# Will this change to a Trainium2 kernel pass its check?

The kernel runs 3 model parts in a row (falcon3, mt5d, qwen306) on the 8 cores of one Trainium2 chip. It is written with Tile and Bass and kept as a source tree under src/, which a build step joins into one file. The check builds it, runs it in the instruction-level simulator with the race detector on, and compares the outputs with a reference. The source before the change passes.

## The change

~~~diff
--- a/src/common/arena.py
+++ b/src/common/arena.py
@@ -14,8 +14,10 @@
         self.base = -(-nc._sbuf_addr_for_side(None) // 32) * 32
         self.slab = nc.alloc_sbuf_tensor("slab", [128, self.total], mybir.dt.uint8)
         self.taken, self.constants = [], set()
-        self.bank = [nc.alloc_psum_tensor(f"bank{i}", [128, 512], F32) for i in range(8)]
-        self.tensors = {b.name: b for b in self.bank}
+        psum = [nc.alloc_psum_tensor(f"banks{i}", [128, 1024], F32) for i in range(4)]
+        self.tensors = {t.name: t for t in psum}
+        self.pair = [t[:] for t in psum]
+        self.bank = [t[:, 512 * h:512 * h + 512] for t in psum for h in range(2)]
     def place(self, name, shape, dtype, at, live):
         end = at + row_bytes(shape, dtype)
         assert at % 32 == 0 and end <= self.total, (name, at, end)
--- a/src/common/kernel.py
+++ b/src/common/kernel.py
@@ -17,7 +17,7 @@
         self.pe, self.act, self.dve, self.pool = (Engine(line) for line in (self.P, self.A, self.V, self.G))
         self.sp = nc.sync
         self.arena = Arena(nc)
-        self.bank = self.arena.bank
+        self.bank, self.pair = self.arena.bank, self.arena.pair
         self.w = Stream(self)
         self.batch = [Batch(self, f"c{i}", line) for i, line in enumerate((self.A, self.A, self.G))]
         self.y0_all = nc.dram_tensor("y0_all", [256, 2048], BF16)
--- a/src/mt5d/cross.py
+++ b/src/mt5d/cross.py
@@ -4,7 +4,7 @@
 from src.mt5d import attention, out
 from src.mt5d.config import DIM, GROUPS, HALVES, OWN, SCALE
 PARTS = (((0, 1), 0, 6), ((2, 3), 0, 6), ((4, 5), 0, 6), (tuple(range(6)), 6, 2))
-BANKS = (0, 1, 2, 7)
+BANKS = (0, 2, 4, 7)
 R, MINUS = 12, 14
 def part(i):
     tiles, core, n = PARTS[i]
@@ -50,27 +50,24 @@
     p = k.m
     for head, token, n, row in GROUPS[g]:
         half = slice(64 * head, 64 * head + 64)
-        for bank, lo, hi in ((g, 0, 512), (3 + g, 512, 640)):
-            mm = k.pe.matmul(k.bank[bank][row:row + n, 0:hi - lo], p.qk[half, 0, token:token + n], p.ck[half, lo:hi], start=True, stop=True)
+        for lo, hi in ((0, 512), (512, 640)):
+            mm = k.pe.matmul(k.pair[g][row:row + n, lo:hi], p.qk[half, 0, token:token + n], p.ck[half, lo:hi], start=True, stop=True)
     return k.P.up(mm)
 def reduced(k, g, full):
-    p = k.m
     k.V.wait(full)
-    k.dve.reduce_max(p.small[:, g:g + 1], k.bank[g][:], X)
-    return k.V.up(k.dve.reduce_max(p.small[:, 3 + g:4 + g], k.bank[3 + g][:, 0:128], X))
+    return k.V.up(k.dve.reduce_max(k.m.small[:, g:g + 1], k.pair[g][:, 0:640], X))
 def shifted(k, g, last, factor):
     p = k.m
-    m, m2, r, minus = (p.small[:, i:i + 1] for i in (g, 3 + g, R + g // 2, MINUS + g // 2))
+    m, r, minus = (p.small[:, i:i + 1] for i in (g, R + g // 2, MINUS + g // 2))
     if g != 1:
         k.V.wait(factor)
         last = k.V.up(k.dve.tensor_scalar(minus, r, -1.0, None, ALU.mult))
     k.V.wait(last)
-    return k.V.up(k.dve.scalar_tensor_tensor(m, m, m2, minus, ALU.max, ALU.mult))
+    return k.V.up(k.dve.tensor_tensor(m, m, minus, ALU.mult))
 def exps(k, g, ready):
     p = k.m
     m, scale = (p.small[:, i:i + 1] for i in (g, R + g // 2))
-    softmax.exps(k, p.cp[g][:, 0:512], k.bank[g][:], m, scale, ready)
-    return softmax.exps(k, p.cp[g][:, 512:640], k.bank[3 + g][:, 0:128], m, scale, ready)
+    return softmax.exps(k, p.cp[g][:], k.pair[g][:, 0:640], m, scale, ready)
 def run(k):
     p = k.m
     mix, w = p.mix_all, p.wo
@@ -116,7 +113,7 @@
     ready.append(shifted(k, 2, reduced(k, 2, full[2]), second))
     own(k, kept)
     done = [exps(k, g, ready[g]) for g in range(3)]
-    turn = lambda g: attention.turned(k, p.cp[g], p.cpT[g], [(g, 0, k.V, k.dve.tensor_copy)] + [(3 + g, 2, k.A, k.act.copy)] * (g == 2), done[g])
+    turn = lambda g: attention.turned(k, p.cp[g], p.cpT[g], [(2 * g, 0, k.V, k.dve.tensor_copy)] + [(2 * g + 1, 2, k.A, k.act.copy)] * (g == 2), done[g])
     weigh = lambda g: attention.weighed(k, g, p.cv, p.cpT[g], 640, turns[g])
     turns = [turn(0), turn(1)]
     k.P.wait(*p.cv_in)
--- a/src/qwen306/ffn.py
+++ b/src/qwen306/ffn.py
@@ -5,7 +5,7 @@
     b = k.bank[bank]
     k.P.wait(after, *loaded)
     k.A.wait(columns(k, b, w, src, 8, depth, 16))
-    k.A.up(k.act.copy(out[:], b[:, 0:128]))
+    return k.A.up(k.act.copy(out[:], b[:, 0:128]))
 def send(k, dst, src):
     k.x.gather(dst[:], src[:], "R p f -> S p R f")
 def total(k, parts_in, bank, out, x):
--- a/src/schedule.py
+++ b/src/schedule.py
@@ -183,6 +183,7 @@
     sum2_in = k.x.to_first(p.sum2[:], lambda r: p.sum2[:, r, :], p.part[1][:])
     with Section(k):
         m_reduce.run(k, (1, 4))
+        warm(k, 7, 5)
     y1_in = m_reduce.send(k)
     k.x.first_has(y0_in, sum2_in, y1_in)
     k.is_first = k.sp_rank == 0
~~~

## Review

The diff rewrites the cross-attention part in src/mt5d/cross.py: BANKS becomes (0, 2, 4, 7), and scores move to two-bank pairs. Which banks does each step of this file use, and which waits stand between their writers and readers?

~~~text
$ cat -n src/mt5d/cross.py | sed -n '1,80p'
1	from src.common import norms, softmax
2	from src.common.kernel import ACT, ALU, X, ds
3	from src.common.warm import warm
4	from src.mt5d import attention, out
5	from src.mt5d.config import DIM, GROUPS, HALVES, OWN, SCALE
6	PARTS = (((0, 1), 0, 6), ((2, 3), 0, 6), ((4, 5), 0, 6), (tuple(range(6)), 6, 2))
7	BANKS = (0, 1, 2, 7)
8	R, MINUS = 12, 14
9	def part(i):
10	    tiles, core, n = PARTS[i]
11	    return slice(tiles[0], tiles[-1] + 1), slice(24 * core, 24 * core + 24 * n)
12	def residual(k):
13	    for (tiles, core, n), bank in zip(PARTS, BANKS):
14	        for i in tiles:
15	            at = 24 * n * (i - tiles[0])
16	            mm = k.pe.matmul(k.bank[bank][:, at:at + 24 * n].rearrange("p (r n) -> p r n", r=n), k.c.ident[:],
17	                             k.m.h_all[:, core:core + n, 24 * i:24 * i + 24], start=i == tiles[0], stop=False, skip_group_check=True)
18	    k.P.up(mm)
19	def product_of(k, i):
20	    tiles, _, n = PARTS[i]
21	    return k.bank[BANKS[i]][:, 0:24 * n * len(tiles)].rearrange("p (i n) -> p i n", n=24 * n)
22	def stream(k, i, full):
23	    k.A.wait(full)
24	    return k.A.up(k.act.copy(k.m.xh[(slice(None), *part(i))], product_of(k, i)))
25	def keep(k, i, after):
26	    k.V.wait(after)
27	    return k.V.up(k.dve.tensor_copy(k.m.xs[(slice(None), *part(i))], product_of(k, i)))
28	def squares(k, i, h_in):
29	    at = (slice(None), *part(i))
30	    k.A.wait(h_in)
31	    return k.A.up(k.act.activation(k.m.xsq[at], k.m.xh[at], ACT.Square))
32	def own(k, after):
33	    k.G.wait(*after)
34	    k.m.x_in = k.G.up(k.pool.tensor_copy(k.m.x[:], k.m.xs[:, :, ds(k.rank * OWN, OWN)]))
35	def q(k, t, bank, tiles):
36	    p = k.m
37	    lo, n = HALVES[t]
38	    for j in tiles:
39	        mm = k.pe.matmul(bank[:, 0:n], p.wcq[:, j, :], p.xh[:, j, lo:lo + n], start=j == 0, stop=j == 5)
40	    return mm
41	def sums(k, t, bank, after):
42	    p = k.m
43	    lo, n = HALVES[t]
44	    k.P.wait(*after)
45	    for row in range(0, 128, n):
46	        for j in range(6):
47	            mm = k.pe.matmul(bank[row:row + n, 0:1], p.xsq[:, j, lo:lo + n], k.c.ones[:, 0:1], start=j == 0, stop=j == 5)
48	    return k.P.up(mm)
49	def scores(k, g):
50	    p = k.m
51	    for head, token, n, row in GROUPS[g]:
52	        half = slice(64 * head, 64 * head + 64)
53	        for bank, lo, hi in ((g, 0, 512), (3 + g, 512, 640)):
54	            mm = k.pe.matmul(k.bank[bank][row:row + n, 0:hi - lo], p.qk[half, 0, token:token + n], p.ck[half, lo:hi], start=True, stop=True)
55	    return k.P.up(mm)
56	def reduced(k, g, full):
57	    p = k.m
58	    k.V.wait(full)
59	    k.dve.reduce_max(p.small[:, g:g + 1], k.bank[g][:], X)
60	    return k.V.up(k.dve.reduce_max(p.small[:, 3 + g:4 + g], k.bank[3 + g][:, 0:128], X))
61	def shifted(k, g, last, factor):
62	    p = k.m
63	    m, m2, r, minus = (p.small[:, i:i + 1] for i in (g, 3 + g, R + g // 2, MINUS + g // 2))
64	    if g != 1:
65	        k.V.wait(factor)
66	        last = k.V.up(k.dve.tensor_scalar(minus, r, -1.0, None, ALU.mult))
67	    k.V.wait(last)
68	    return k.V.up(k.dve.scalar_tensor_tensor(m, m, m2, minus, ALU.max, ALU.mult))
69	def exps(k, g, ready):
70	    p = k.m
71	    m, scale = (p.small[:, i:i + 1] for i in (g, R + g // 2))
72	    softmax.exps(k, p.cp[g][:, 0:512], k.bank[g][:], m, scale, ready)
73	    return softmax.exps(k, p.cp[g][:, 512:640], k.bank[3 + g][:, 0:128], m, scale, ready)
74	def run(k):
75	    p = k.m
76	    mix, w = p.mix_all, p.wo
77	    product = lambda i, tiles, n: out.product(k, out.side_by_side(k.bank[BANKS[i]], n, PARTS[i][0][0]), w, mix, tiles, 24 * PARTS[i][1], n, first=False)
78	    k.P.wait(*p.w_in["wo"], *p.w_in["wcq"])
79	    full = [k.P.up(product(u, PARTS[u][0], 144)) for u in range(3)]
80	    p.mix_arrived = full[0]
~~~

Each part keeps its product in k.bank[BANKS[i]] (lines 13-21), read by stream and keep; old scores put group g in banks g and 3+g. Following run from line 80: what order do products, q, sums, scores and turned have, and which banks do q and sums take?

~~~text
$ cat -n src/mt5d/cross.py | sed -n '80,140p'
80	    p.mix_arrived = full[0]
81	    h_in, kept, sq = [], [], []
82	    for u in range(3):
83	        h_in.append(stream(k, u, full[u]))
84	        kept.append(keep(k, u, h_in[u]))
85	        if u < 2:
86	            sq.append(squares(k, u, h_in[u]))
87	    k.P.wait(h_in[1])
88	    q(k, 0, k.bank[6], range(4))
89	    product(3, (0, 1, 2), 48)
90	    k.P.wait(h_in[2])
91	    q_in = k.P.up(q(k, 0, k.bank[6], (4, 5)))
92	    full = k.P.up(product(3, (3, 4, 5), 48))
93	    sq.append(squares(k, 2, h_in[2]))
94	    k.A.wait(q_in)
95	    q_in = k.A.up(k.act.activation(p.qk[:, 0, 0:128], k.bank[6][:, 0:128], ACT.Copy, scale=SCALE))
96	    full = sums(k, 0, k.bank[5], sq), full
97	    h_in.append(stream(k, 3, full[1]))
98	    factor = norms.rsqrt(k, p.small[:, R:R + 1], k.bank[5][:, 0:1], DIM, full[0])
99	    late = squares(k, 3, h_in[3])
100	    kept.append(keep(k, 3, h_in[3]))
101	    k.P.wait(q_in, *kept[:2])
102	    full = [scores(k, 0), scores(k, 1)]
103	    warm(k, 6, 2)
104	    k.P.wait(kept[3])
105	    q_in = k.P.up(q(k, 1, k.bank[7], range(6)))
106	    last = [reduced(k, 0, full[0])]
107	    k.V.wait(q_in)
108	    q_in = k.V.up(k.dve.tensor_scalar(p.qk[:, 0, 128:192], k.bank[7][:, 0:64], SCALE, None, ALU.mult))
109	    ready = [shifted(k, 0, last[0], factor)]
110	    read, second = norms.power(k, p.small[:, R + 1:R + 2], k.bank[5][:, 0:1], DIM, sums(k, 1, k.bank[5], [late, factor]))
111	    warm(k, 6, 1)
112	    k.P.wait(q_in, read, kept[2])
113	    full.append(scores(k, 2))
114	    warm(k, 6, 2)
115	    ready.append(shifted(k, 1, reduced(k, 1, full[1]), factor))
116	    ready.append(shifted(k, 2, reduced(k, 2, full[2]), second))
117	    own(k, kept)
118	    done = [exps(k, g, ready[g]) for g in range(3)]
119	    turn = lambda g: attention.turned(k, p.cp[g], p.cpT[g], [(g, 0, k.V, k.dve.tensor_copy)] + [(3 + g, 2, k.A, k.act.copy)] * (g == 2), done[g])
120	    weigh = lambda g: attention.weighed(k, g, p.cv, p.cpT[g], 640, turns[g])
121	    turns = [turn(0), turn(1)]
122	    k.P.wait(*p.cv_in)
123	    weighs = [weigh(0)]
124	    turns.append(turn(2))
125	    weighs += [weigh(1), weigh(2)]
126	    for t in range(2):
127	        attention.divided(k, t, *weighs[t + 1])
~~~

Line 112 puts waits on kept[2] and the power read before scores 2, covering new banks 4 and 5; line 101 covers banks 0 and 2. Lines 74-127 do not show the banks of weighed. Where in src/mt5d are banks named?

~~~text
$ grep -rnE 'bank\[|\.bank\b|BANKS|\.residual\(|cross\.|warm\(|pair\b' src/mt5d
src/mt5d/reduce.py:6:    b = k.bank[banks[0]]
src/mt5d/reduce.py:9:    b = k.bank[banks[1]].bitcast(BF16)
src/mt5d/cross.py:7:BANKS = (0, 1, 2, 7)
src/mt5d/cross.py:13:    for (tiles, core, n), bank in zip(PARTS, BANKS):
src/mt5d/cross.py:16:            mm = k.pe.matmul(k.bank[bank][:, at:at + 24 * n].rearrange("p (r n) -> p r n", r=n), k.c.ident[:],
src/mt5d/cross.py:21:    return k.bank[BANKS[i]][:, 0:24 * n * len(tiles)].rearrange("p (i n) -> p i n", n=24 * n)
src/mt5d/cross.py:39:        mm = k.pe.matmul(bank[:, 0:n], p.wcq[:, j, :], p.xh[:, j, lo:lo + n], start=j == 0, stop=j == 5)
src/mt5d/cross.py:47:            mm = k.pe.matmul(bank[row:row + n, 0:1], p.xsq[:, j, lo:lo + n], k.c.ones[:, 0:1], start=j == 0, stop=j == 5)
src/mt5d/cross.py:54:            mm = k.pe.matmul(k.bank[bank][row:row + n, 0:hi - lo], p.qk[half, 0, token:token + n], p.ck[half, lo:hi], start=True, stop=True)
src/mt5d/cross.py:59:    k.dve.reduce_max(p.small[:, g:g + 1], k.bank[g][:], X)
src/mt5d/cross.py:60:    return k.V.up(k.dve.reduce_max(p.small[:, 3 + g:4 + g], k.bank[3 + g][:, 0:128], X))
src/mt5d/cross.py:72:    softmax.exps(k, p.cp[g][:, 0:512], k.bank[g][:], m, scale, ready)
src/mt5d/cross.py:73:    return softmax.exps(k, p.cp[g][:, 512:640], k.bank[3 + g][:, 0:128], m, scale, ready)
src/mt5d/cross.py:77:    product = lambda i, tiles, n: out.product(k, out.side_by_side(k.bank[BANKS[i]], n, PARTS[i][0][0]), w, mix, tiles, 24 * PARTS[i][1], n, first=False)
src/mt5d/cross.py:88:    q(k, 0, k.bank[6], range(4))
src/mt5d/cross.py:91:    q_in = k.P.up(q(k, 0, k.bank[6], (4, 5)))
src/mt5d/cross.py:95:    q_in = k.A.up(k.act.activation(p.qk[:, 0, 0:128], k.bank[6][:, 0:128], ACT.Copy, scale=SCALE))
src/mt5d/cross.py:96:    full = sums(k, 0, k.bank[5], sq), full
src/mt5d/cross.py:98:    factor = norms.rsqrt(k, p.small[:, R:R + 1], k.bank[5][:, 0:1], DIM, full[0])
src/mt5d/cross.py:103:    warm(k, 6, 2)
src/mt5d/cross.py:105:    q_in = k.P.up(q(k, 1, k.bank[7], range(6)))
src/mt5d/cross.py:108:    q_in = k.V.up(k.dve.tensor_scalar(p.qk[:, 0, 128:192], k.bank[7][:, 0:64], SCALE, None, ALU.mult))
src/mt5d/cross.py:110:    read, second = norms.power(k, p.small[:, R + 1:R + 2], k.bank[5][:, 0:1], DIM, sums(k, 1, k.bank[5], [late, factor]))
src/mt5d/cross.py:111:    warm(k, 6, 1)
src/mt5d/cross.py:114:    warm(k, 6, 2)
src/mt5d/memory.py:6:        b = k.bank[bank].bitcast(BF16)
src/mt5d/memory.py:18:        b = k.bank[bank]
src/mt5d/memory.py:24:    p, b = k.m, k.bank[bank]
src/mt5d/memory.py:35:    p.cv_in.append(line.up(copy(p.cv[:, lo:hi, :], k.bank[bank][:, 0:128 * (hi - lo)].rearrange("p (t n) -> p t n", n=128))))
src/mt5d/attention.py:7:HALF_BANKS = ((3, 7), (4, 6))
src/mt5d/attention.py:11:        k.pe.matmul(k.bank[3 + g][:, 0:128], c.ident[:], c.causal[:], start=True, stop=True)
src/mt5d/attention.py:13:        k.pe.matmul(k.bank[5][rows, 128:192], c.ident[rows, rows], c.causal[rows, rows], start=True, stop=True)
src/mt5d/attention.py:16:    b = k.bank[3 + g]
src/mt5d/attention.py:24:    rows = k.bank[3 + g][:, 0:KEYS[g]]
src/mt5d/attention.py:35:        b = k.bank[bank].bitcast(BF16)
src/mt5d/attention.py:44:    for bank, lhsT in zip(HALF_BANKS[g // 2], (lambda at, t, head: c.ones[at, 0:64], lambda at, t, head: v[at, t, 64 * head:64 * head + 64])):
src/mt5d/attention.py:48:                mm = k.pe.matmul(k.bank[bank][64 * head:64 * head + 64, token:token + n], lhsT(at, t, head), pT[at, t, row:row + n],
src/mt5d/attention.py:59:    warm(k, 2, 2)
src/mt5d/attention.py:68:    total, mix = (k.bank[i][:, lo:lo + n] for i in HALF_BANKS[t])
src/mt5d/ffn.py:7:        full = qkv.product(k, w[:, :, 128 * m:128 * m + 128], k.bank[m], 192 * i)
(52 lines in all)
~~~

Line 112 of src/mt5d/cross.py places waits before scores 2, but nothing read shows the order of calls around run. What stands before and after the cross run in src/schedule.py?

~~~text
$ cat -n src/schedule.py | sed -n '60,135p'
60	        for group in (2, 3):
61	            load.gate_up(k, group)
62	        load.down(k, 0, 4)
63	        k.w.depth = 6
64	        ffn.finish(k, lambda: tables(k, SILU))
65	        down.first(k)
66	        down.product(k, (4, 5))
67	        m_load.heads(k, lambda i: load.down(k, 1, 4, (i,)))
68	        k.w.hold(p.bank_free[0], p.bank_free[1])
69	        m_load.memory(k)
70	    down.send(k)
71	def mt5d(k):
72	    p = k.m
73	    with Section(k):
74	        qkv.gained(k, ("wq", "wk", "wv"), "mt5d_g_a")
75	        down.others(k, 6)
76	        down.product(k, (6,))
77	    with Section(k):
78	        tables(k, LN_EXP)
79	        p.norm.square(p.y0[:], reduce.add_up(k, 4))
80	        down.product(k, (8,), by_dve=True)
81	    qkv.send(k, p.y0)
82	    with Section(k):
83	        k.w.hold(p.norm.factors(k.bank[5]))
84	        m_load.cross_attention(k)
85	        m_load.paired(k, "gate", "w_gate")
86	        down.product(k, (7,))
87	    qkv.send_factors(k)
88	    with Section(k):
89	        memory.turn(k, range(5), (4, 5, 6, 7, 4))
90	    with Section(k):
91	        m_attention.run(k)
92	        k.w.hold(p.mix_in)
93	        k.w.depth = 1
94	        q_load.keys(k, 0, 2)
95	    mix = m_attention.send(k)
96	    with Section(k):
97	        qkv.gained(k, ("wcq",), "mt5d_g_c")
98	        cross.residual(k)
99	        memory.keys(k, (4, 5))
100	        memory.take_values(k, 6, 0, 4, memory.values(k, 6, 0, 4), k.A, k.act.copy)
101	        memory.take_values(k, 3, 4, 5, memory.values(k, 3, 4, 5), k.V, k.dve.tensor_copy)
102	        reduce.copy(k)
103	        q_attention.zeros(k)
104	        q_qkv.gains(k)
105	    k.x.arrive(mix, block=True)
106	    down.send_rest(k, 0, 144)
107	    with Section(k):
108	        cross.run(k)
109	        k.w.hold(p.mix_arrived)
110	        k.w.depth = 6
111	        m_load.head_rows(k, "co")
112	        q_load.keys(k, 2, 4)
113	        m_load.paired(k, "up", "w_up")
114	        load.down(k, 2, 4)
115	        q_load.keys(k, 4, 8)
116	        k.w.hold(*out.parts(k, "wco", (0, 1, 2, 5)))
117	        k.w.depth = 1
118	        q_load.values(k, 0, 1)
119	    out.send(k)
120	    with Section(k):
121	        k.turner.run(k, 6, (4, 6, 7))
122	        down.product(k, (9, 10, 11))
123	    with Section(k):
124	        out.take(k, 5, p.x[:])
125	        p.norm.begin(p.x[:], "mt5d_g_m", p.x_in, p.h)
126	        down.product(k, (12,), by_dve=True)
127	    qkv.send(k, p.h)
128	    with Section(k):
129	        k.w.hold(p.norm.factors(k.bank[6]))
130	        k.w.depth = 6
131	        m_load.plain(k, "down", "w_down")
132	        q_load.front(k, "q")
133	        q_load.front(k, "kv")
134	        tables(k, GELU)
135	        down.product(k, (13, 14))
~~~

attention.py line 7 gives weighed and divided banks 3, 7 and 4, 6. src/schedule.py lines 98-99 run cross.residual, which would now open a sum in bank 4, then memory.keys(k, (4, 5)). Which columns does keys write and read in bank 4, and with which start flag?

~~~text
$ cat -n src/mt5d/memory.py | sed -n '1,36p'
1	from src.common.arena import BF16
2	def turn(k, tiles, banks):
3	    p, c, free = k.m, k.c, {}
4	    k.P.wait(*p.w_in["mem"])
5	    for t, bank in zip(tiles, banks):
6	        b = k.bank[bank].bitcast(BF16)
7	        k.P.wait(free.get(bank))
8	        for j in range(6):
9	            full = k.pe.transpose(b[:, 128 * j:128 * j + 128], p.mem[:, t, j::6], c.ident[:])
10	        line, copy = (k.A, k.act.copy) if t % 2 else (k.V, k.dve.tensor_copy)
11	        line.wait(k.P.up(full))
12	        free[bank] = line.up(copy(p.memT[:, :, 128 * t:128 * t + 128], b[:, 0:768].rearrange("p (j n) -> p j n", j=6)))
13	        p.memT_in.append(free[bank])
14	def keys(k, banks):
15	    p = k.m
16	    k.P.wait(*p.memT_in, *p.w_in["wck"])
17	    for bank, lo, hi, line, copy in ((banks[0], 0, 512, k.V, k.dve.tensor_copy), (banks[1], 512, 640, k.A, k.act.copy)):
18	        b = k.bank[bank]
19	        for j in range(6):
20	            mm = k.pe.matmul(b[:, 0:hi - lo], p.wck[:, j, :], p.memT[:, j, lo:hi], start=j == 0, stop=j == 5)
21	        line.wait(k.P.up(mm))
22	        line.up(copy(p.ck[:, lo:hi], b[:, 0:hi - lo]))
23	def values(k, bank, lo, hi, at=0):
24	    p, b = k.m, k.bank[bank]
25	    k.P.wait(*p.memT_in, *p.w_in["wcv"])
26	    for t in range(lo, hi):
27	        c = at + 128 * (t - lo)
28	        for j in range(6):
29	            mm = k.pe.matmul(b[:, c:c + 128], p.memT[:, j, 128 * t:128 * t + 128], p.wcv[:, j, :], start=t == lo and j == 0, stop=j == 5,
30	                             skip_group_check=True)
31	    return k.P.up(mm)
32	def take_values(k, bank, lo, hi, full, line, copy):
33	    p = k.m
34	    line.wait(full)
35	    p.cv_in.append(line.up(copy(p.cv[:, lo:hi, :], k.bank[bank][:, 0:128 * (hi - lo)].rearrange("p (t n) -> p t n", n=128))))
~~~

The schedule puts memory.keys(k, (4, 5)) between cross.residual and cross.run. From HALF_BANKS at line 7 of src/mt5d/attention.py: in what order do weighed and turned touch banks 3, 4, 6 and 7, and on which waits?

~~~text
$ cat -n src/mt5d/attention.py | sed -n '1,80p'
1	from src.common import softmax
2	from src.common.arena import BF16
3	from src.common.kernel import ACT, ALU, X
4	from src.common.warm import warm
5	from src.mt5d import qkv
6	from src.mt5d.config import GROUPS, HALVES, KEYS, SCALE
7	HALF_BANKS = ((3, 7), (4, 6))
8	def masked(k):
9	    c = k.c
10	    for g in range(2):
11	        k.pe.matmul(k.bank[3 + g][:, 0:128], c.ident[:], c.causal[:], start=True, stop=True)
12	    for rows in (slice(64), slice(64, 128)):
13	        k.pe.matmul(k.bank[5][rows, 128:192], c.ident[rows, rows], c.causal[rows, rows], start=True, stop=True)
14	def scores(k, g):
15	    p, n = k.m, KEYS[g]
16	    b = k.bank[3 + g]
17	    k.P.wait(p.qk_in)
18	    for head, token, rows, row in GROUPS[g]:
19	        half = slice(64 * head, 64 * head + 64)
20	        mm = k.pe.matmul(b[row:row + rows, 0:n], p.qk[half, 0, token:token + rows], p.qk[half, 1, 0:n], start=False, stop=True, skip_group_check=True)
21	    return k.P.up(mm)
22	def exps(k, g, full):
23	    p = k.m
24	    rows = k.bank[3 + g][:, 0:KEYS[g]]
25	    m = p.small[:, g:g + 1]
26	    k.V.wait(full)
27	    ready = softmax.shift(k, m, SCALE, k.V.up(k.dve.reduce_max(m, rows, X)))
28	    return softmax.exps(k, p.p[g][:], rows, m, SCALE, ready)
29	def turned(k, p, pT, banks, rows):
30	    keys, tiles, marks = p.shape[1], pT.shape[1], []
31	    k.P.wait(rows)
32	    for i, (bank, lo, line, copy) in enumerate(banks):
33	        hi = banks[i + 1][1] if i + 1 < len(banks) else tiles
34	        n = min(128, keys - 128 * lo)
35	        b = k.bank[bank].bitcast(BF16)
36	        for t in range(lo, hi):
37	            full = k.pe.transpose(b[0:n, 128 * (t - lo):128 * (t - lo) + 128], p[:, 128 * t:128 * t + n], k.c.ident[:])
38	        line.wait(k.P.up(full))
39	        marks.append(line.up(copy(pT[0:n, lo:hi, :], b[0:n, 0:128 * (hi - lo)].rearrange("p (t n) -> p t n", n=128))))
40	    return marks
41	def weighed(k, g, v, pT, keys, turns):
42	    c, tiles, marks = k.c, range(-(-keys // 128)), []
43	    k.P.wait(*turns)
44	    for bank, lhsT in zip(HALF_BANKS[g // 2], (lambda at, t, head: c.ones[at, 0:64], lambda at, t, head: v[at, t, 64 * head:64 * head + 64])):
45	        for head, token, n, row in GROUPS[g]:
46	            for t in tiles:
47	                at = slice(0, min(128, keys - 128 * t))
48	                mm = k.pe.matmul(k.bank[bank][64 * head:64 * head + 64, token:token + n], lhsT(at, t, head), pT[at, t, row:row + n],
49	                                 start=t == 0, stop=t == tiles[-1], skip_group_check=True)
50	        marks.append(k.P.up(mm))
51	    return marks
52	def run(k):
53	    p = k.m
54	    qkv.run(k)
55	    masked(k)
56	    full = [scores(k, g) for g in range(3)]
57	    done = [exps(k, g, full[g]) for g in range(3)]
58	    qkv.turn_v(k)
59	    warm(k, 2, 2)
60	    turns = [turned(k, p.p[g], p.pT[g], [(g, 0, k.V, k.dve.tensor_copy)] + [(3 + g, 1, k.A, k.act.copy)] * (g == 2), done[g]) for g in range(3)]
61	    k.P.wait(p.v_in)
62	    marks = [weighed(k, g, p.v, p.pT[g], KEYS[g], turns[g]) for g in range(3)]
63	    for t in range(2):
64	        divided(k, t, *marks[t + 1])
65	def divided(k, t, sums, full):
66	    p = k.m
67	    lo, n = HALVES[t]
68	    total, mix = (k.bank[i][:, lo:lo + n] for i in HALF_BANKS[t])
69	    inv = p.inv[:, lo:lo + n]
70	    k.A.wait(sums)
71	    k.A.wait(k.A.up(k.act.activation(inv, total, ACT.Ln)))
72	    k.V.wait(k.A.up(k.act.activation(inv, inv, ACT.Exp, scale=-1.0)), full)
73	    p.mix_in = k.V.up(k.dve.tensor_tensor(p.mix[:, lo:lo + n], mix, inv, ALU.mult))
74	def send(k):
75	    return k.x.gather(k.m.mix_all[:], k.m.mix[:], "R p f -> S p R f", late=True)
~~~

Still unread is how part 2's product adds to what residual left in its bank. From line 77 of src/mt5d/cross.py: which lines define out.product and out.side_by_side, and what start flags do they give the matmuls?

~~~text
$ grep -rnE 'def |start=|matmul|return|side_by_side' src/mt5d/out.py
4:def product(k, out, w, mix, tiles, lo, n, first=True):
7:            mm = k.pe.matmul(out(i), w[:, c, pairs(i)], mix[:, c, lo:lo + n], start=first and i == tiles[0] and c == 0, stop=c == 5,
9:    return mm
10:def side_by_side(bank, n, first=0):
11:    return lambda i: bank[:, n * (i - first):n * (i - first) + n]
12:def parts(k, name, banks):
18:            mm = k.pe.matmul(k.bank[bank][:, 192 * (i % 2):192 * (i % 2) + 192], w[:, pairs(i)], p.mix[:], start=i == tiles[0], stop=True,
27:    return last.values()
28:def send(k):
30:def take(k, bank, x):
~~~

memory.keys writes bank 4 columns 0:512 with start at j 0 (lines 17-20), while cross's product adds with first=False. keys and divided name no wait between their bank 4 reads and later PE writes. From the diff's src/common/kernel.py: what does Section order?

~~~text
$ cat -n src/common/kernel.py | sed -n '1,75p'
1	import concourse.bass as bass
2	from concourse import mybir
3	from src.common.arena import BF16, Arena
4	from src.common.lines import Engine, Line
5	from src.common.stream import Batch, Stream
6	ACT = mybir.ActivationFunctionType
7	ALU = mybir.AluOpType
8	X = mybir.AxisListType.X
9	ds = bass.ds
10	class Kernel:
11	    def __init__(self, tc, ins, outs):
12	        self.tc, self.nc, self.ins, self.outs = tc, tc.nc, ins, outs
13	        self.counters, self.section = [], None
14	        nc = tc.nc
15	        self.P, self.A, self.V, self.G, self.S = (Line(self, e, n) for e, n in (
16	            (nc.tensor, "pe"), (nc.scalar, "act"), (nc.vector, "dve"), (nc.gpsimd, "pool"), (nc.sync, "sp")))
17	        self.pe, self.act, self.dve, self.pool = (Engine(line) for line in (self.P, self.A, self.V, self.G))
18	        self.sp = nc.sync
19	        self.arena = Arena(nc)
20	        self.bank = self.arena.bank
21	        self.w = Stream(self)
22	        self.batch = [Batch(self, f"c{i}", line) for i, line in enumerate((self.A, self.A, self.G))]
23	        self.y0_all = nc.dram_tensor("y0_all", [256, 2048], BF16)
24	        self.y1_all = nc.dram_tensor("y1_all", [192, 768], BF16)
~~~

No wait between DVE's read of bank 4 in keys and the next PE write there stands in the lines read. src/schedule.py uses Section around both. Where are Section, wait and up defined in src/common?

~~~text
$ grep -rnE 'class |def |barrier' src/common
src/common/tokens.py:1:def pairs(i):
src/common/products.py:2:def plain(i):
src/common/products.py:4:def columns(k, bank, w, src, tiles, depth, tokens, how=pairs, at=0):
src/common/products.py:10:def added(k, out, parts, last=None, first=True):
src/common/warm.py:1:def warm(k, bank, count):
src/common/arena.py:6:def row_bytes(shape, dtype):
src/common/arena.py:11:class Arena:
src/common/arena.py:12:    def __init__(self, nc):
src/common/arena.py:19:    def place(self, name, shape, dtype, at, live):
src/common/arena.py:29:    def region(self, name, at=0.0, size=None):
src/common/arena.py:35:class Region:
src/common/arena.py:36:    def __init__(self, arena, at, end):
src/common/arena.py:38:    def take(self, name, shape, dtype, live):
src/common/lines.py:1:class Counter:
src/common/lines.py:2:    def __init__(self, k, name):
src/common/lines.py:5:    def up(self, ins, by=1, line=None):
src/common/lines.py:10:def implies(mark, other):
src/common/lines.py:13:class Line(Counter):
src/common/lines.py:14:    def __init__(self, k, eng, name):
src/common/lines.py:17:    def up(self, ins):
src/common/lines.py:23:    def wait(self, *marks):
src/common/lines.py:32:class Engine:
src/common/lines.py:33:    def __init__(self, line):
src/common/lines.py:35:    def __getattr__(self, name):
src/common/lines.py:37:        def call(*args, **kw):
src/common/lines.py:44:class Section:
src/common/lines.py:45:    def __init__(self, k):
src/common/lines.py:47:    def __enter__(self):
src/common/lines.py:54:    def touch(self, mark, name, writes):
src/common/lines.py:57:    def marks(self, name):
src/common/lines.py:64:    def __exit__(self, *exc):
src/common/stream.py:3:class Stream:
src/common/stream.py:4:    def __init__(self, k):
src/common/stream.py:8:    def load(self, tensor, dst, src):
src/common/stream.py:19:    def hold(self, *marks):
src/common/stream.py:21:    def hold_sent(self, tensor):
src/common/stream.py:25:class Batch:
src/common/stream.py:26:    def __init__(self, k, name, line):
src/common/stream.py:28:    def load(self, tensor, dst, src):
src/common/stream.py:31:    def close(self):
(78 lines in all)
~~~

Section is defined in src/common/lines.py from line 44, with touch and marks that track names; kernel.py did not show the ordering. Does Section order a PE write of a bank behind reads of another section, and do its names tell one bank from its pair?

~~~text
$ cat -n src/common/lines.py | sed -n '1,80p'
1	class Counter:
2	    def __init__(self, k, name):
3	        self.k, self.sem, self.n, self.base, self.clocks = k, k.tc.alloc_semaphore(name), 0, 0, {}
4	        k.counters.append(self)
5	    def up(self, ins, by=1, line=None):
6	        ins.then_inc(self.sem, by)
7	        self.n += by
8	        self.clocks[self.n] = dict(line.seen)
9	        return self, self.n
10	def implies(mark, other):
11	    (who, n), (c, m) = mark, other
12	    return n >= m if who is c else who.clocks[n].get(c, 0) >= m
13	class Line(Counter):
14	    def __init__(self, k, eng, name):
15	        super().__init__(k, name)
16	        self.eng, self.seen, self.name, self.open = eng, {}, name, set()
17	    def up(self, ins):
18	        mark = super().up(ins, 1, self)
19	        for touched in self.open:
20	            self.k.section.touch(mark, *touched)
21	        self.open = set()
22	        return mark
23	    def wait(self, *marks):
24	        for m in marks:
25	            if m is None:
26	                continue
27	            who, n = m
28	            if n > who.base and n > self.seen.get(who, 0):
29	                self.eng.wait_ge(who.sem, n - who.base)
30	                for c, v in (*who.clocks[n].items(), (who, n)):
31	                    self.seen[c] = max(v, self.seen.get(c, 0))
32	class Engine:
33	    def __init__(self, line):
34	        self.line = line
35	    def __getattr__(self, name):
36	        method, line = getattr(self.line.eng, name), self.line
37	        def call(*args, **kw):
38	            named = (("out" if i == 0 else "", a) for i, a in enumerate(args))
39	            for key, a in (*named, *kw.items()):
40	                if hasattr(a, "tensor"):
41	                    line.open.add((a.tensor.name, key in ("out", "accum_out")))
42	            return method(*args, **kw)
43	        return call
44	class Section:
45	    def __init__(self, k):
46	        self.k, self.done, self.last = k, {}, {}
47	    def __enter__(self):
48	        for c in self.k.counters:
49	            c.base = c.n
50	        self.body = self.k.tc.tile_critical(done=self.done)
51	        self.body.__enter__()
52	        self.k.section = self
53	        return self
54	    def touch(self, mark, name, writes):
55	        who, n = mark
56	        self.last.setdefault((name, writes), {})[who] = n
57	    def marks(self, name):
58	        found = dict(self.last.get((name, True), {}))
59	        if not (found and name in self.k.arena.constants):
60	            for who, n in self.last.get((name, False), {}).items():
61	                found[who] = max(n, found.get(who, 0))
62	        found = list(found.items())
63	        return [m for m in found if not any(implies(o, m) for o in found if o is not m)]
64	    def __exit__(self, *exc):
65	        if exc[0] is None:
66	            for c in self.k.counters:
67	                if c.n > c.base:
68	                    self.done[c.sem, c.n - c.base] = []
69	                assert not getattr(c, "open", None), f"{c.name}: no mark behind the uses of {c.open}"
70	            for name in dict.fromkeys(name for name, _ in self.last):
71	                for who, n in self.marks(name):
72	                    self.done.setdefault((who.sem, n - who.base), []).append(self.k.arena.tensors[name][:])
73	        self.k.section = None
74	        return self.body.__exit__(*exc)
~~~

lines.py 54-72 record each use under its tensor name and hand them to Tile, so both banks of a pair share one name across sections. Does the library give an access pattern bitcast, which the halves now need, and what does its group check do with keys' start over residual's open sum?

~~~text
$ grep -rnE 'skip_group_check|def bitcast|pending_zero|accumulation_group|pending group|group_check|crosses? .*bank|bank.*cross' lib/concourse
(library or docs, not printed)
~~~

lib/concourse/ap.pyi line 86 gives an access pattern bitcast; bass_primitives_rust.pyi line 729 only declares skip_group_check, so the group check stays undecided. Do the pages in docs/ say what start does to an open sum, whether that is refused, and what one read over two banks does?

~~~text
$ grep -rnE 'group check|skip_group|accumulation group|start=(True|False)|two banks|bank boundary|cross.{0,20}bank|span.{0,20}bank' docs
(library or docs, not printed)
~~~

The docs answered: start clears a bank's accumulation bits in the 32-partition quadrants that the matmul writes; in the simulator, a checked start over a group still open in the same bank and quadrant raises, and a matmul that skips the group check is exempt from that error. They also limit one matmul to one bank; the matched lines did not settle a read over two banks. Residual skips the check and keys does not. What does the check on the changed kernel report?

## Verdict

1. BANKS becomes (0, 2, 4, 7). cross.residual (cross.py 12-18) now leaves part 2 of the residual, tiles 4 and 5 for cores 0 to 5, in bank 4 with stop=False. Before, it lay in bank 2.
2. schedule.py 98-99 then runs memory.keys(k, (4, 5)). memory.py 17-20 writes bank 4, columns 0:512, with start=True at j 0. Part 2 takes columns 0:288 (24 * 6 * 2), so keys overwrites it. The old banks 0, 1, 2 and 7 were touched neither by keys (4, 5) nor by the values (6, 3).
3. cross.run line 79 adds with first=False: part 2 becomes product plus key values instead of product plus residual. stream and keep carry it into xh and xs.
4. Race: both writes are PE instructions in order, and keys waits for no reader of residual. DVE's read of bank 4 in keys lies one section earlier; lines.py 54-72 hands such uses to Tile, which likely orders them.
5. Scores: kept[0] and kept[1] (line 101) guard banks 0 and 2; kept[2] and the power read (line 112) guard 4 and 5. Turned waits for done. These close.
6. Open: earlier readers of banks 1 and 3, softmax.exps over 640 columns, the ffn return, the added warm in bank 7, and whether the group check raises at keys. The lost residual weighs most: likely finite, wrong numbers.

Forecast: wrong values.

## The check

~~~text
tile_stack_falcon3_mt5d_qwen306.py: 41 modules, 1899 lines
Relative error of output 0 in the simulator: 4.505e-03
Relative error of output 1 in the simulator: 6.432e-01
Relative error of output 2 in the simulator: 5.252e-01
E   AssertionError: relative error 6.432126e-01 > 2e-2 in output 1
E   assert 0.6432126272526382 < 0.02
1 failed
~~~

## Finding the cause

Output 0 is right and outputs 1 and 2 are wrong, which fits the residual lost in bank 4. The section with keys also calls qkv.gained, reduce.copy, q_attention.zeros and q_qkv.gains. Before keys moves to bank 1: do those functions touch a bank?

~~~text
$ grep -rnE '^def |bank|BANK|pe\.' src
src/main.py:3:def input_shard_spec():
src/main.py:5:def tile_stack_falcon3_mt5d_qwen306_kernel(tc, ins, outs):
src/schedule.py:11:def tables(k, name):
src/schedule.py:13:def falcon3(k):
src/schedule.py:38:        k.c.turn_cols(k, k.bank[6])
src/schedule.py:68:        k.w.hold(p.bank_free[0], p.bank_free[1])
src/schedule.py:71:def mt5d(k):
src/schedule.py:83:        k.w.hold(p.norm.factors(k.bank[5]))
src/schedule.py:129:        k.w.hold(p.norm.factors(k.bank[6]))
src/schedule.py:142:        down.move(k, 15, k.bank[3], tiles[0])
src/schedule.py:147:def qwen306(k):
src/schedule.py:177:        factor = p.norm.factors(k.bank[6])
src/schedule.py:196:def run(tc, ins, outs):
src/qwen306/attention.py:5:def zeros(k):
src/qwen306/attention.py:10:def scores(k, A, B, C):
src/qwen306/attention.py:12:    b, n = k.bank[C], k.bank[A]
src/qwen306/attention.py:14:    new = k.P.up(k.pe.matmul(n[:, 0:16], p.qrow[:].rearrange("p j n -> p (j n)"), p.k[:], start=True, stop=True))
src/qwen306/attention.py:17:            mm = k.pe.matmul(b[32 * j:32 * j + 32, :], p.qpad[:, 4 * j + i, :], p.kT[:, 4 * j + i, :], start=i == 0, stop=i == 3)
src/qwen306/attention.py:28:def turned(k, A, B, C):
src/qwen306/attention.py:30:    t = k.bank[B].bitcast(BF16)
src/qwen306/attention.py:32:    k.pe.transpose(t[0:16, 512:640], p.p[:, 512:528], c.ident[:])
src/qwen306/attention.py:34:        mm = k.pe.transpose(t[:, 128 * i:128 * i + 128], p.p[:, 128 * i:128 * i + 128], c.ident[:])
src/qwen306/attention.py:40:    s = k.bank[C]
src/qwen306/attention.py:41:    k.A.wait(k.P.up(k.pe.matmul(s[:, 0:32], r.to_broadcast([128, 128]), c.ident_f[:].rearrange("p (j n) -> p j n", j=4)[:, :, 0:8], start=True, stop=True)))
src/qwen306/attention.py:43:def mixed(k, A):
src/qwen306/attention.py:46:    o = k.bank[A]
src/qwen306/attention.py:47:    k.pe.matmul(o[:, 0:32], p.v[:], p.pT[0:16, 4, :], start=True, stop=False, skip_group_check=True)
src/qwen306/attention.py:51:            mm = k.pe.matmul(o[:, 2 * i:2 * i + 2], p.v_past[i // 2][:, i % 2, t, :], p.pT[:, t, 2 * i:2 * i + 2], start=False, stop=t == 3, skip_group_check=True)
src/qwen306/ffn.py:4:def parts(k, w, src, depth, bank, out, after, loaded):
src/qwen306/ffn.py:5:    b = k.bank[bank]
src/qwen306/ffn.py:9:def send(k, dst, src):
src/qwen306/ffn.py:11:def total(k, parts_in, bank, out, x):
src/qwen306/ffn.py:13:    b = k.bank[bank]
src/qwen306/ffn.py:16:def hidden(k, factor, bank):
src/qwen306/ffn.py:18:    b = k.bank[bank]
src/qwen306/ffn.py:28:def rows(k, total_in, banks):
src/qwen306/ffn.py:32:        b = k.bank[banks[h]].bitcast(BF16)
src/qwen306/ffn.py:34:            full = k.pe.transpose(b[0:16, 128 * i:128 * i + 128], p.y2T[:, 4 * h + i, :], c.ident[:])
src/qwen306/ffn.py:39:def store(k):
src/qwen306/cache.py:5:    def run(self, k, count, banks):
(331 lines in all)
~~~

The bodies of functions named gained, gains, zeros and copy decide whether they touch a bank: where are those definitions, and where in src/ does a bank stand?

~~~text
$ grep -rnE 'def (gained|gains|zeros|copy)\(|bank\[|memory\.keys' src
src/schedule.py:38:        k.c.turn_cols(k, k.bank[6])
src/schedule.py:83:        k.w.hold(p.norm.factors(k.bank[5]))
src/schedule.py:99:        memory.keys(k, (4, 5))
src/schedule.py:129:        k.w.hold(p.norm.factors(k.bank[6]))
src/schedule.py:142:        down.move(k, 15, k.bank[3], tiles[0])
src/schedule.py:177:        factor = p.norm.factors(k.bank[6])
src/qwen306/attention.py:5:def zeros(k):
src/qwen306/attention.py:12:    b, n = k.bank[C], k.bank[A]
src/qwen306/attention.py:30:    t = k.bank[B].bitcast(BF16)
src/qwen306/attention.py:40:    s = k.bank[C]
src/qwen306/attention.py:46:    o = k.bank[A]
src/qwen306/ffn.py:5:    b = k.bank[bank]
src/qwen306/ffn.py:13:    b = k.bank[bank]
src/qwen306/ffn.py:18:    b = k.bank[bank]
src/qwen306/ffn.py:32:        b = k.bank[banks[h]].bitcast(BF16)
src/qwen306/cache.py:10:            ps = k.bank[bank].bitcast(BF16)
src/qwen306/qkv.py:7:    b = k.bank[A]
src/qwen306/qkv.py:13:def gains(k):
src/qwen306/qkv.py:22:    b, v = k.bank[B], k.bank[C]
src/qwen306/qkv.py:25:    mark = p.norm.sums(k.bank[A], column=True)
src/qwen306/qkv.py:36:    s_in = k.V.up(k.dve.tensor_scalar(p.r[:], k.bank[A][:, 0:16], scale / DIM, scale * EPS, ALU.mult, ALU.add))
src/qwen306/qkv.py:38:    k.A.wait(k.A.up(k.act.activation(p.col[:], k.bank[A][0:16, 64:65], ACT.Ln, bias=c.eps[0:16, :], scale=1.0 / DIM)))
src/qwen306/qkv.py:40:    n, r = k.bank[A], k.bank[D]
src/common/products.py:7:            mm = k.pe.matmul(bank[:, at + tokens * i:at + tokens * i + tokens], w[:, j, how(i)], src[:, j, :],
src/common/warm.py:4:        mm = k.pe.matmul(k.bank[bank][:], k.c.zero[:, 0:128], k.c.zero[:], start=True, stop=True)
src/common/norms.py:17:    mm = k.P.up(k.pe.matmul(bank[:, 0:128], c.ones_f[:], diag[:, t, :], start=True, stop=True))
src/common/norms.py:19:    return k.A.up(k.act.copy(out, bank[:, 0:128]))
src/common/norms.py:40:            mm = k.pe.matmul(bank[:, 0:n], k.c.ones[:], self.sq[:, i, :], start=i == 0, stop=i == self.tiles - 1)
src/common/norms.py:43:                mm = k.pe.matmul(bank[0:n, 64:65], self.sq[:, i, :], k.c.ones[:, 0:1], start=False, stop=i == self.tiles - 1, skip_group_check=True)
src/common/norms.py:49:        done = rsqrt(k, self.factor[:], bank[:, 0:n], self.dim, mark)
src/common/norms.py:51:            done = rsqrt(k, column, bank[0:n, 64:65], self.dim, mark)
src/mt5d/reduce.py:6:    b = k.bank[banks[0]]
src/mt5d/reduce.py:9:    b = k.bank[banks[1]].bitcast(BF16)
src/mt5d/cross.py:16:            mm = k.pe.matmul(k.bank[bank][:, at:at + 24 * n].rearrange("p (r n) -> p r n", r=n), k.c.ident[:],
src/mt5d/cross.py:21:    return k.bank[BANKS[i]][:, 0:24 * n * len(tiles)].rearrange("p (i n) -> p i n", n=24 * n)
src/mt5d/cross.py:39:        mm = k.pe.matmul(bank[:, 0:n], p.wcq[:, j, :], p.xh[:, j, lo:lo + n], start=j == 0, stop=j == 5)
src/mt5d/cross.py:47:            mm = k.pe.matmul(bank[row:row + n, 0:1], p.xsq[:, j, lo:lo + n], k.c.ones[:, 0:1], start=j == 0, stop=j == 5)
src/mt5d/cross.py:74:    product = lambda i, tiles, n: out.product(k, out.side_by_side(k.bank[BANKS[i]], n, PARTS[i][0][0]), w, mix, tiles, 24 * PARTS[i][1], n, first=False)
src/mt5d/cross.py:85:    q(k, 0, k.bank[6], range(4))
src/mt5d/cross.py:88:    q_in = k.P.up(q(k, 0, k.bank[6], (4, 5)))
(98 lines in all)
~~~

Line 74 of src/mt5d/cross.py calls out.product with first=False; its lines after 7 were not shown whole. Which skip flag and which write does the product make into the part's bank?

~~~text
$ cat -n src/mt5d/out.py | sed -n '1,40p'
1	from src.common.kernel import ACT, ALU
2	from src.common.products import added
3	from src.common.tokens import pairs
4	def product(k, out, w, mix, tiles, lo, n, first=True):
5	    for i in tiles:
6	        for c in range(6):
7	            mm = k.pe.matmul(out(i), w[:, c, pairs(i)], mix[:, c, lo:lo + n], start=first and i == tiles[0] and c == 0, stop=c == 5,
8	                             skip_group_check=True)
9	    return mm
10	def side_by_side(bank, n, first=0):
11	    return lambda i: bank[:, n * (i - first):n * (i - first) + n]
12	def parts(k, name, banks):
13	    p, last = k.m, {}
14	    w, flag = getattr(p, name), k.c.core[:, 0:1]
15	    k.P.wait(p.mix_in, *p.w_in[name])
16	    for tiles, bank, line in zip(((0, 1), (2, 3), (4,), (5,)), banks, (k.V, k.A, k.V, k.A)):
17	        for i in tiles:
18	            mm = k.pe.matmul(k.bank[bank][:, 192 * (i % 2):192 * (i % 2) + 192], w[:, pairs(i)], p.mix[:], start=i == tiles[0], stop=True,
19	                             skip_group_check=True)
20	        line.wait(k.P.up(mm))
21	        for i in tiles:
22	            out, src = p.part[:, :, i, :], k.bank[bank][:, 192 * (i % 2):192 * (i % 2) + 192].rearrange("p (s n) -> p s n", s=8)
23	            if line is k.V:
24	                last[line] = k.V.up(k.dve.tensor_scalar(out, src, flag, None, ALU.mult))
25	            else:
26	                last[line] = k.A.up(k.act.activation(out, src, ACT.Copy, scale=flag))
27	    return last.values()
28	def send(k):
29	    k.x.scatter(k.m.part_in[:], k.m.part[:].rearrange("p s i n -> p s (i n)"), "R p S f -> S p R f")
30	def take(k, bank, x):
31	    p = k.m
32	    k.V.wait(added(k, k.bank[bank][:, 0:144], lambda s: p.part_in[:, s, :]))
33	    p.x_in = k.V.up(k.dve.tensor_tensor(p.x[:], k.bank[bank][:, 0:144].rearrange("p (i n) -> p i n", i=6), x, ALU.add))
~~~

reduce.copy stands in the same section as keys (src/schedule.py line 102). src/mt5d/reduce.py takes its banks at lines 6 and 9 from an argument. Which of its functions touch a bank, and does copy?

~~~text
$ cat -n src/mt5d/reduce.py | sed -n '1,40p'
1	from src.common.arena import BF16
2	from src.common.kernel import ALU
3	from src.common.products import added
4	def run(k, banks):
5	    p, c = k.m, k.c
6	    b = k.bank[banks[0]]
7	    k.V.wait(added(k, b[:, 0:144], lambda s: p.part_in[:, s, :]))
8	    total = k.V.up(k.dve.tensor_tensor(p.y1T[:], b[:, 0:144].rearrange("p (i n) -> p i n", i=6), p.x[:, :, 0:24], ALU.add))
9	    b = k.bank[banks[1]].bitcast(BF16)
10	    k.P.wait(total)
11	    for i in range(6):
12	        full = k.pe.transpose(b[0:24, 128 * i:128 * i + 128], p.y1T[:, i, :], c.ident[:])
13	    k.A.wait(k.P.up(full))
14	    src = b[0:24, 0:768].rearrange("p (c m n) -> p c m n", c=3, m=2)
15	    k.A.up(k.act.copy(p.y1r[:].rearrange("p (c n m) -> p c m n", c=3, m=2), src))
16	def send(k):
17	    return k.x.to_first(k.y1_all[:, :], lambda r: k.y1_all[24 * r:24 * r + 24, :], k.m.y1r[:])
18	def store(k):
19	    k.sp.dma_start(out=k.outs[1][:, :], in_=k.y1_all[:, :], cond=k.is_first)
~~~

The lines showed that mt5d's own reduce.py has no copy; out.product adds with the group check skipped and start off (lines 7-8). The definition of reduce.copy and the bodies of gained, gains and zeros were not shown, so their banks stay unread. Does the kernel pass with keys in bank 1, which the new BANKS leaves free?

The message names relative error 0.643 in output 1 and 0.525 in output 2, with output 0 correct. The change to BANKS at cross.py line 7 moves part 2 of the residual from bank 2 to bank 4. In src/schedule.py, cross.residual (line 98) fills bank 4, and memory.keys(k, (4, 5)) on line 99 follows on the same engine: memory.py line 20 starts at j 0 and writes columns 0:512 of that bank. Part 2 lies in columns 0:288. Later out.product adds with first=False, so tiles 4 and 5 of cores 0 to 5 hold product plus key values. Output 2 likely inherits the error. The group check raised nothing. Bank 1 held part 1 before the change and is now held by no part of the residual.

~~~diff
--- a/src/schedule.py
+++ b/src/schedule.py
@@ -96,7 +96,7 @@
     with Section(k):
         qkv.gained(k, ("wcq",), "mt5d_g_c")
         cross.residual(k)
-        memory.keys(k, (4, 5))
+        memory.keys(k, (1, 5))
         memory.take_values(k, 6, 0, 4, memory.values(k, 6, 0, 4), k.A, k.act.copy)
         memory.take_values(k, 3, 4, 5, memory.values(k, 3, 4, 5), k.V, k.dve.tensor_copy)
         reduce.copy(k)
~~~

The kernel likely passes: residual holds banks 0, 2, 4 and 7, keys takes 1 and 5, values take 6 and 3, so these share no bank. Outputs 1 and 2 likely return below the limit of 2e-2, and output 0 should stay at about 4.5e-03.

~~~text
tile_stack_falcon3_mt5d_qwen306.py: 41 modules, 1899 lines
Relative error of output 0 in the simulator: 4.505e-03
Relative error of output 1 in the simulator: 7.318e-03
Relative error of output 2 in the simulator: 7.252e-03
1 passed
~~~

## Why

The change sets BANKS in src/mt5d/cross.py to (0, 2, 4, 7), so cross.residual leaves part 2, tiles 4 and 5 of cores 0 to 5, in columns 0:288 of bank 4. In src/schedule.py, memory.keys(k, (4, 5)) follows on the next line and writes columns 0:512 of bank 4, with start=True at j 0. out.product then adds with first=False, so part 2 becomes product plus key values. The changed kernel failed with relative error 6.432e-01 in output 1. With keys moved to banks (1, 5) as the only further edit, it passed, with 7.318e-03 there.

The residual sums waiting for cross.run's product held where memory.keys wrote other banks, before the change and in the version that passed; the run in which both used bank 4 failed.

Read before the verdict: src/mt5d/cross.py:1-80, src/mt5d/cross.py:80-140, src/schedule.py:60-135, src/mt5d/memory.py:1-36, src/mt5d/attention.py:1-80, src/common/kernel.py:1-75, src/common/lines.py:1-80.
